# Will this change to a Trainium2 kernel pass its check?

The kernel runs 3 model parts in a row (internvit, dcn, santa) on the 8 cores of one Trainium2 chip. It is written with Tile and Bass and kept as a source tree under src/, which a build step joins into one file. The check builds it, runs it in the instruction-level simulator with the race detector on, and compares the outputs with a reference. The source before the change passes.

## The change

~~~diff
--- a/src/dcn/plan.py
+++ b/src/dcn/plan.py
@@ -3,12 +3,12 @@
 def buffers():
     return [
         Buf("dcn_bc0p1", [128, 2], F32, "load", "dcn_first"),
-        Buf("dcn_xT", [128, 8, 8, 64], BF16, "iv_up0", "dcn_first"),
+        Buf("dcn_xT", [128, 8, 8, 64], BF16, "iv_proj1", "dcn_first"),
         Buf("dcn_own", [128, 2, 8, 64], BF16, "dcn_first", "dcn_first"),
         Buf("dcn_hid1", [128, 2, 8, 64], BF16, "dcn_first", "dcn_deep3"),
-        Buf("dcn_hid1r", [128, 8, 2, 64], BF16, "iv_up0", "dcn_deep2"),
+        Buf("dcn_hid1r", [128, 8, 2, 64], BF16, "iv_proj1", "dcn_deep2"),
         Buf("dcn_x1", [128, 2, 8, 64], BF16, "dcn_first", "dcn_deep3"),
-        Buf("dcn_x1r", [128, 8, 2, 64], BF16, "iv_up0", "dcn_cross1"),
+        Buf("dcn_x1r", [128, 8, 2, 64], BF16, "iv_proj1", "dcn_cross1"),
         Buf("dcn_hid2", [128, 8, 64], BF16, "dcn_deep2", "dcn_deep3"),
         Buf("dcn_x2", [128, 16, 64], BF16, "dcn_cross1", "dcn_join"),
         Buf("dcn_c", [128, 16, 64], BF16, "dcn_cross1", "sa_norm"),
--- a/src/internvit/front.py
+++ b/src/internvit/front.py
@@ -24,32 +24,33 @@
     pairs = norm_in.turn_rows(env, turns)
     qkv.values(env, 0, mms)
     norm_in.spread(env, 1, pairs)
-    units.early_maxima()
     qkv.keys_queries(env, 1, mms)
-    qkv.values(env, 1, mms)
-    return units, mms
-def vectors(env, ring):
-    for page in (0, 1):
-        env.vectors.turn(page, ring)
-    proj.scaled_biases(env)
-    fold.bias(env, ring)
-    fold.gain(env)
-    for half in (0, 1):
-        proj.residual(env, half, ring)
+    units.early_maxima(0)
+    qkv.values(env, 1, mms, lambda: units.early_maxima(1))
+    return units
 def attention(env, units):
     sb = env.sb
     env.stream.enter("iv_attend0", 8)
     units.late_maxima()
-    first = Project(env, 0, units.row)
-    steps = {11: first.project, 12: first.center, 13: first.send}
+    first = Project(env, 0, units.plain)
+    steps = {
+        9: [
+            lambda: env.exchange.scatter(sb["iv_mixr0"][:], sb["iv_mixT"][:, 0]),
+            lambda: env.vectors.turn(0, units.plain),
+            lambda: env.vectors.turn(1, units.plain),
+        ],
+        10: [lambda: proj.scaled_biases(env), lambda: proj.residual(env, 0, units.plain)],
+        11: [lambda: fold.bias(env, units.plain), lambda: fold.gain(env), first.project],
+        12: [first.center],
+        13: [first.send],
+        14: [lambda: proj.residual(env, 1, units.plain)],
+    }
     for k in range(16):
         if k % 4 == 0 and k:
             env.stream.enter(f"iv_attend{k // 4}")
         units.slot(k)
-        if k == 8:
-            env.exchange.scatter(sb["iv_mixr0"][:], sb["iv_mixT"][:, 0])
-        if k in steps:
-            steps[k]()
+        for step in steps.get(k, []):
+            step()
     units.finish()
     env.exchange.scatter(sb["iv_mixr1"][:], sb["iv_mixT"][:, 1])
 
--- a/src/internvit/plan.py
+++ b/src/internvit/plan.py
@@ -45,10 +45,10 @@
     out += halves("iv_tmp", [128, 8, 64], F32, proj, finish)
     out += halves("iv_inv_m", [128, 2, 64], F32, proj, normed)
     out += halves("iv_h2", [128, 8, 64], BF16, proj, down)
-    out += halves("iv_h2all", [128, 8, 8, 64], BF16, ("load", "iv_up0"), up)
+    out += halves("iv_h2all", [128, 8, 8, 64], BF16, ("load", "iv_proj1"), up)
     out += halves("iv_hid", [128, 4, 512], BF16, up, down)
     out += halves("iv_part", [128, 8, 8, 64], BF16, down, ("iv_down1", "dcn_cross1"))
-    out += halves("iv_recv", [128, 8, 512], BF16, ("iv_up0", "iv_up0"), finish)
+    out += halves("iv_recv", [128, 8, 512], BF16, ("iv_proj1", "iv_proj1"), finish)
     out += halves("iv_yT", [128, 8, 64], BF16, finish, ("sa_norm", "sa_norm"))
     out += halves("iv_rows", [64, 1024], BF16, ("sa_norm", "sa_norm"), ("sa_finish", "sa_finish"))
     return out
--- a/src/internvit/qkv.py
+++ b/src/internvit/qkv.py
@@ -21,12 +21,14 @@
         for h in (0, 1):
             rows = slice(64 * h, 64 * h + 64)
             evac.biased(nc, "dve" if h else "act", sb[f"iv_{name}{h}"][0:64, tokens], ps[rows, :], bias[rows, :])
-def values(env, half, ring):
+def values(env, half, ring, between=None):
     nc, sb = env.nc, env.sb
     ps = ring.next([128, 4, 128])
     for i in range(4):
         t = 4 * half + i
         accumulate(nc, ps[:, i, :], [(sb["iv_hT"][:, c, t * 128 : (t + 1) * 128], sb["iv_wv"][:, c, :]) for c in range(CHUNKS)])
+        if between and i == 1:
+            between()
     out = sb["iv_v"][:, 4 * half : 4 * half + 4, :].rearrange("p t (g e) -> p t g e", e=64)
     for h in (0, 1):
         bias = repeat(sb["iv_bv"][:, 64 * h : 64 * h + 64], 1, 4)
--- a/src/internvit/scores.py
+++ b/src/internvit/scores.py
@@ -2,27 +2,28 @@
 from src.common.tokens import CUTS, pick
 from src.internvit.config import SCALE
 UNITS = [(0, 0), (0, 1), (1, 0), (1, 1)]
-AHEAD = 6
+AHEAD = 7
 class Attention:
     def __init__(self, env):
         self.env, self.nc, self.sb = env, env.nc, env.sb
-        self.plain, self.shifted = env.banks.ring(0, 1), env.banks.ring(2, 4)
-        self.mixed, self.row = env.banks.ring(6), env.banks.ring(7)
-        self.scores, self.acc = {}, {}
+        self.plain, self.shifted, self.mixed = env.banks.ring(0, 1), env.banks.ring(2, 4), env.banks.ring(6, 7)
+        self.scores, self.acc, self.rows = {}, {}, {}
     def row_maxima(self, u, i, b):
         half, h = UNITS[u]
         q, k, t = self.sb[f"iv_q{h}"], self.sb[f"iv_k{h}"], 4 * half + i
         ps = self.plain.next([128, 512])
         self.nc.tensor.matmul(ps[:], q[:, t * 128 : (t + 1) * 128], k[:, b * 512 : (b + 1) * 512], start=True, stop=True)
         softmax.row_max(self.nc, self.sb[f"iv_tops{u}"][:, i, b : b + 1], ps[:])
+    def least(self, u):
+        softmax.minus_max(self.nc, self.sb[f"iv_max{UNITS[u][1]}"][:, :, 64:65], self.sb[f"iv_tops{u}"][:])
+    def turn_maxima(self, u):
+        ps = self.rows[u] = self.plain.next([65, 4, 128])
+        for i in range(4):
+            self.nc.tensor.matmul(ps[:, i, :], self.sb[f"iv_max{UNITS[u][1]}"][:, i, :], self.env.consts.identity[:], start=True, stop=True)
     def shift(self, u):
         half, h = UNITS[u]
-        nc, top = self.nc, self.sb[f"iv_max{h}"]
-        softmax.minus_max(nc, top[:, :, 64:65], self.sb[f"iv_tops{u}"][:])
-        ps = self.row.next([65, 4, 128])
-        for i in range(4):
-            nc.tensor.matmul(ps[:, i, :], top[:, i, :], self.env.consts.identity[:], start=True, stop=True)
-        nc.scalar.copy(self.sb[f"iv_q{h}"][64:65, half * 512 : (half + 1) * 512], ps[64:65].rearrange("p i n -> p (i n)"))
+        ps = self.rows.pop(u)
+        self.nc.scalar.copy(self.sb[f"iv_q{h}"][64:65, half * 512 : (half + 1) * 512], ps[64:65].rearrange("p i n -> p (i n)"))
     def shifted_scores(self, slot):
         u, pair = divmod(slot, 4)
         half, h = UNITS[u]
@@ -51,19 +52,27 @@
         for first, n, row in CUTS[half]:
             out = self.sb["iv_mixT"][mine, half, :, first : first + n]
             self.nc.vector.tensor_mul(out, pick(acc[mine, :], half, first, n, row), pick(inv[mine, 0, :], half, first, n, row))
-    def early_maxima(self):
-        for u in (0, 1):
-            for i in range(4):
-                self.row_maxima(u, i, 0)
+    def early_maxima(self, u):
+        for i in range(4):
+            self.row_maxima(u, i, 0)
     def late_maxima(self):
         for i in range(4):
             self.row_maxima(0, i, 1)
+        self.least(0)
+        self.row_maxima(1, 0, 1)
+        self.turn_maxima(0)
         self.shift(0)
-        for i in range(2):
+        for i in (1, 2):
             self.row_maxima(1, i, 1)
         self.shifted_scores(0)
     def slot(self, k):
         self.weights(k)
+        if k % 4 == 2 and k < 14:
+            self.shift(k // 4 + 1)
+        if k % 4 == 1 and k > 4:
+            self.divide(k // 4 - 1)
+        if k % 4 == 1 and k < 13:
+            self.least(k // 4 + 1)
         if k < 15:
             self.shifted_scores(k + 1)
         u, i = divmod(k + AHEAD, 4)
@@ -72,10 +81,8 @@
                 self.row_maxima(u, i, b)
         if k:
             self.gather_values(k - 1)
-        if i == 0 and 1 <= u - 1 < 4:
-            self.shift(u - 1)
-        if k and k % 4 == 0:
-            self.divide(k // 4 - 1)
+        if k % 4 == 1 and k < 13:
+            self.turn_maxima(k // 4 + 1)
     def finish(self):
         self.gather_values(15)
         self.divide(3)
--- a/src/schedule.py
+++ b/src/schedule.py
@@ -22,7 +22,7 @@
 from src.santa import norm as sa_norm
 from src.santa import plan as sa_plan
 from src.santa import weights as sa_weights
-STAGES = ["load", "iv_norm", "iv_attend0", "iv_attend1", "iv_attend2", "iv_proj0", "iv_attend3", "iv_up0", "iv_proj1", "iv_down0"]
+STAGES = ["load", "iv_norm", "iv_attend0", "iv_attend1", "iv_attend2", "iv_proj0", "iv_attend3", "iv_proj1", "iv_up0", "iv_down0"]
 STAGES += ["iv_up1", "iv_finish0", "iv_down1", "dcn_first", "dcn_deep2", "dcn_cross1", "dcn_deep3", "dcn_join"]
 STAGES += ["sa_norm", "sa_up", "sa_down", "sa_finish"]
 LAYOUT = {"y0_0": (64, 1024), "y0_1": (64, 1024), "y1": (64, 2048), "y2": (24, 2048)}
@@ -40,11 +40,8 @@
         stack.enter_context(tc.manual_schedule(engines={ENG.PE, ENG.Activation, ENG.DVE}))
         setup(env)
         with env.exchange.open([sb["iv_mixr0"][:], sb["iv_mixr1"][:], sb["iv_h2all0"][:]], 3, "first"):
-            units, ring = front.keys_and_values(env)
-            front.vectors(env, ring)
-            dcn_first.bias_plus_one(env)
+            units = front.keys_and_values(env)
             front.attention(env, units)
-        env.stream.enter("iv_up0")
         landing = [sb[n][:] for n in ("iv_h2all1", "iv_recv0", "iv_recv1", "dcn_xT", "dcn_hid1r", "dcn_x1r")]
         with env.exchange.open(landing, 6, "second"):
             perceptron(env)
@@ -69,16 +66,18 @@
     env.stream.enter("iv_norm", 8)
 def perceptron(env):
     ring, small = env.banks.ring(0, 1, 2, 3, 4, 5), env.banks.ring(6, 7)
+    env.stream.enter("iv_up0", 4)
     second = front.Project(env, 1, small)
-    mlp.up(env, 0, ring, (0, 1))
     second.project()
+    mlp.up(env, 0, ring, (0,))
+    second.center()
+    mlp.up(env, 0, ring, (1,))
+    second.send()
     mlp.up(env, 0, ring, (2, 3))
-    second.center()
     env.stream.enter("iv_down0")
-    mlp.down(env, 0, ring, range(2))
-    second.send()
-    mlp.down(env, 0, ring, range(2, 8))
+    mlp.down(env, 0, ring)
     send_part(env, 0)
+    dcn_first.bias_plus_one(env)
     env.stream.enter("iv_up1")
     mlp.up(env, 1, ring)
     env.stream.enter("iv_finish0")
~~~

## Review

The change moves stage iv_proj1 before iv_up0, opens buffers at iv_proj1, and merges PSUM rings. src/schedule.py holds the stage order that the change edits. Where are stages entered, buffers placed and exchanges opened in src/schedule.py?

~~~text
$ cat -n src/schedule.py | sed -n '1,80p'
1	from contextlib import ExitStack
2	from src.common import consts, vectors
3	from src.common.arena import Arena
4	from src.common.banks import Banks
5	from src.common.env import Env
6	from src.common.kinds import ENG, PSUM
7	from src.common.tables import LN_EXP
8	from src.common.tokens import CUTS
9	from src.dcn import config as dcn_config
10	from src.dcn import first as dcn_first
11	from src.dcn import output as dcn_output
12	from src.dcn import plan as dcn_plan
13	from src.dcn import rest as dcn_rest
14	from src.dcn import weights as dcn_weights
15	from src.internvit import config as iv_config
16	from src.internvit import finish, front, mlp, qkv
17	from src.internvit import plan as iv_plan
18	from src.internvit import weights as iv_weights
19	from src.santa import config as sa_config
20	from src.santa import finish as sa_finish
21	from src.santa import mlp as sa_mlp
22	from src.santa import norm as sa_norm
23	from src.santa import plan as sa_plan
24	from src.santa import weights as sa_weights
25	STAGES = ["load", "iv_norm", "iv_attend0", "iv_attend1", "iv_attend2", "iv_proj0", "iv_attend3", "iv_up0", "iv_proj1", "iv_down0"]
26	STAGES += ["iv_up1", "iv_finish0", "iv_down1", "dcn_first", "dcn_deep2", "dcn_cross1", "dcn_deep3", "dcn_join"]
27	STAGES += ["sa_norm", "sa_up", "sa_down", "sa_finish"]
28	LAYOUT = {"y0_0": (64, 1024), "y0_1": (64, 1024), "y1": (64, 2048), "y2": (24, 2048)}
29	def run(tc, ins, outs):
30	    with ExitStack() as stack:
31	        pool = stack.enter_context(tc.tile_pool(name="arena", bufs=1))
32	        psum = stack.enter_context(tc.tile_pool(name="banks", bufs=1, space=PSUM))
33	        weights = iv_weights.weights(ins) + dcn_weights.weights(ins) + sa_weights.weights(ins)
34	        bufs = consts.buffers(STAGES[0], STAGES[-1]) + vectors.buffers(STAGES[0], STAGES[-1])
35	        bufs += iv_plan.buffers() + dcn_plan.buffers() + sa_plan.buffers()
36	        bufs += [b for w in weights for b in w.buffers()]
37	        env = Env(tc, ins, outs, Arena(pool, STAGES, bufs), Banks(psum), LAYOUT)
38	        env.stream.add(iv_weights.first_loads(ins), weights)
39	        sb = env.sb
40	        stack.enter_context(tc.manual_schedule(engines={ENG.PE, ENG.Activation, ENG.DVE}))
41	        setup(env)
42	        with env.exchange.open([sb["iv_mixr0"][:], sb["iv_mixr1"][:], sb["iv_h2all0"][:]], 3, "first"):
43	            units, ring = front.keys_and_values(env)
44	            front.vectors(env, ring)
45	            dcn_first.bias_plus_one(env)
46	            front.attention(env, units)
47	        env.stream.enter("iv_up0")
48	        landing = [sb[n][:] for n in ("iv_h2all1", "iv_recv0", "iv_recv1", "dcn_xT", "dcn_hid1r", "dcn_x1r")]
49	        with env.exchange.open(landing, 6, "second"):
50	            perceptron(env)
51	            dcn_columns(env)
52	        env.stream.enter("dcn_deep2")
53	        with env.exchange.open([sb["sa_hall"][:], sb["sa_recv"][:]] + env.outputs.landing("y0_0", "y0_1", "y1", "y2"), 6, "third"):
54	            santa(env, *dcn_tokens(env))
55	def setup(env):
56	    env.tables.use(LN_EXP)
57	    env.stream.enter("load", 8)
58	    iv_weights.early_columns(env)
59	    qkv.prepare(env)
60	    for page, prefix, names in (
61	        (0, "internvit", iv_config.VECTORS),
62	        (0, "dcn", dcn_config.VECTORS),
63	        (1, "dcn", dcn_config.MORE_VECTORS),
64	        (1, "santa", sa_config.VECTORS),
65	    ):
66	        for v in names:
67	            env.vectors.load(page, f"{prefix}_{v}", env.ins[f"{prefix}_{v}"][:], env.nc.gpsimd)
68	    iv_weights.own_rows(env)
69	    env.stream.enter("iv_norm", 8)
70	def perceptron(env):
71	    ring, small = env.banks.ring(0, 1, 2, 3, 4, 5), env.banks.ring(6, 7)
72	    second = front.Project(env, 1, small)
73	    mlp.up(env, 0, ring, (0, 1))
74	    second.project()
75	    mlp.up(env, 0, ring, (2, 3))
76	    second.center()
77	    env.stream.enter("iv_down0")
78	    mlp.down(env, 0, ring, range(2))
79	    second.send()
80	    mlp.down(env, 0, ring, range(2, 8))
~~~

src/schedule.py line 3 imports Arena from src/common/arena.py, likely the memory placement. How does it turn the first and last stage of a buffer into an address and into a lifetime?

~~~text
$ cat -n src/common/arena.py | sed -n '1,51p'
1	from src.common.kinds import size_of
2	ALIGN = 64
3	LIMIT = 207 * 1024
4	class Buf:
5	    def __init__(self, name, shape, dtype, first, last, need=None):
6	        self.name, self.shape, self.dtype, self.first, self.last, self.need = name, list(shape), dtype, first, last, need
7	    def bytes(self):
8	        n = size_of(self.dtype)
9	        for d in self.shape[1:]:
10	            n *= d
11	        return -(-n // ALIGN) * ALIGN
12	class Plan:
13	    def __init__(self, bufs, stages):
14	        self.at = {s: i for i, s in enumerate(stages)}
15	        self.stages = stages
16	        self.placed = []
17	        self.offset, self.born = {}, {}
18	        fixed = [b for b in bufs if b.first is not None]
19	        for b in sorted(fixed, key=lambda b: (-b.bytes(), self.at[b.first], b.name)):
20	            assert self.put(b, self.at[b.first]), f"arena: no room for {b.name}"
21	        for b in bufs:
22	            if b.first is None:
23	                assert any(self.put(b, s) for s in range(self.at[b.need] + 1)), f"arena: no room for weight {b.name}"
24	    def put(self, b, born):
25	        last = self.at[b.last]
26	        assert born <= last, b.name
27	        busy = sorted((o, o + n) for o, n, lo, hi in self.placed if lo <= last and born <= hi)
28	        spot = 0
29	        for start, end in busy:
30	            if spot + b.bytes() <= start:
31	                break
32	            spot = max(spot, end)
33	        if spot + b.bytes() > LIMIT:
34	            return False
35	        self.placed.append((spot, b.bytes(), born, last))
36	        self.offset[b.name], self.born[b.name] = spot, self.stages[born]
37	        return True
38	    def peak(self):
39	        return max(o + n for o, n, _, _ in self.placed)
40	class Arena:
41	    def __init__(self, pool, stages, bufs):
42	        self.pool = pool
43	        self.bufs = {b.name: b for b in bufs}
44	        assert len(self.bufs) == len(bufs), "two buffers of one name"
45	        self.plan = Plan(bufs, stages)
46	        self.tiles = {}
47	    def __getitem__(self, name):
48	        if name not in self.tiles:
49	            b = self.bufs[name]
50	            self.tiles[name] = self.pool.tile(b.shape, b.dtype, name=name, tag=name, offset=self.plan.offset[name])
51	        return self.tiles[name]
~~~

The change gives the attention function of src/internvit/front.py new steps. What did Project, vectors and attention do before the change?

~~~text
$ cat -n src/internvit/front.py | sed -n '1,54p'
1	from src.internvit import fold, norm_in, proj, qkv
2	from src.internvit.scores import Attention
3	class Project:
4	    def __init__(self, env, half, ring):
5	        self.env, self.half, self.ring = env, half, ring
6	    def project(self):
7	        self.env.stream.enter(f"iv_proj{self.half}")
8	        proj.project(self.env, self.half, self.ring)
9	        self.norm = proj.Norm(self.env, self.half, self.ring)
10	    def center(self):
11	        self.norm.center()
12	    def send(self):
13	        self.norm.scale()
14	        sb, half = self.env.sb, self.half
15	        self.env.exchange.gather(sb[f"iv_h2all{half}"][:], sb[f"iv_h2{half}"][:], "R p c t -> S p R c t")
16	def keys_and_values(env):
17	    turns, mms = env.banks.ring(2, 3, 4, 5), env.banks.ring(6, 7)
18	    units = Attention(env)
19	    norm_in.normalize(env, 0)
20	    pairs = norm_in.turn_rows(env, turns)
21	    norm_in.spread(env, 0, pairs)
22	    norm_in.normalize(env, 1)
23	    qkv.keys_queries(env, 0, mms)
24	    pairs = norm_in.turn_rows(env, turns)
25	    qkv.values(env, 0, mms)
26	    norm_in.spread(env, 1, pairs)
27	    units.early_maxima()
28	    qkv.keys_queries(env, 1, mms)
29	    qkv.values(env, 1, mms)
30	    return units, mms
31	def vectors(env, ring):
32	    for page in (0, 1):
33	        env.vectors.turn(page, ring)
34	    proj.scaled_biases(env)
35	    fold.bias(env, ring)
36	    fold.gain(env)
37	    for half in (0, 1):
38	        proj.residual(env, half, ring)
39	def attention(env, units):
40	    sb = env.sb
41	    env.stream.enter("iv_attend0", 8)
42	    units.late_maxima()
43	    first = Project(env, 0, units.row)
44	    steps = {11: first.project, 12: first.center, 13: first.send}
45	    for k in range(16):
46	        if k % 4 == 0 and k:
47	            env.stream.enter(f"iv_attend{k // 4}")
48	        units.slot(k)
49	        if k == 8:
50	            env.exchange.scatter(sb["iv_mixr0"][:], sb["iv_mixT"][:, 0])
51	        if k in steps:
52	            steps[k]()
53	    units.finish()
54	    env.exchange.scatter(sb["iv_mixr1"][:], sb["iv_mixT"][:, 1])
~~~

In src/internvit/plan.py iv_h2all and iv_recv change stage. What first and last stages do the iv buffers have?

~~~text
$ cat -n src/internvit/plan.py | sed -n '1,54p'
1	from src.common.arena import Buf
2	from src.common.kinds import BF16, F32
3	def halves(name, shape, dtype, first, last):
4	    return [Buf(f"{name}{b}", shape, dtype, first[b], last[b]) for b in (0, 1)]
5	def buffers():
6	    out = [
7	        Buf("iv_h", [128, 4, 1024], BF16, "iv_norm", "iv_norm"),
8	        Buf("iv_stats", [128, 8, 2, 6], F32, "iv_norm", "iv_norm"),
9	        Buf("iv_mv", [128, 8, 2], F32, "iv_norm", "iv_norm"),
10	        Buf("iv_rstd", [128, 8, 2], F32, "iv_norm", "iv_norm"),
11	        Buf("iv_hT", [128, 8, 1024], BF16, "iv_norm", "iv_norm"),
12	        Buf("iv_wq", [128, 8, 128], BF16, "load", "iv_norm"),
13	        Buf("iv_wk", [128, 8, 128], BF16, "load", "iv_norm"),
14	        Buf("iv_wv", [128, 8, 128], BF16, "load", "iv_norm"),
15	        Buf("iv_bv", [128, 128], BF16, "load", "iv_norm"),
16	        Buf("iv_early_raw", [128, 18], BF16, "load", "iv_norm"),
17	        Buf("iv_early", [128, 18], F32, "load", "iv_norm"),
18	        Buf("iv_v", [128, 8, 256], BF16, "load", "iv_attend3"),
19	        Buf("iv_mixT", [128, 2, 8, 64], BF16, "iv_attend0", "iv_down0"),
20	        Buf("iv_own", [64, 2, 1024], BF16, "load", "iv_norm"),
21	        Buf("iv_lsb_a", [128, 8], F32, "load", "iv_proj1"),
22	        Buf("iv_lsb_m", [128, 8], F32, "load", "iv_proj1"),
23	        Buf("iv_bm", [128, 8], BF16, "iv_norm", "iv_norm"),
24	        Buf("iv_bup", [128, 4], F32, "iv_norm", "iv_up1"),
25	    ]
26	    out += [Buf(f"iv_tops{u}", [128, 4, 2], F32, "load", "iv_attend3") for u in range(4)]
27	    out += [Buf(f"iv_x{t}", [128, 1024], BF16, "load", "iv_norm") for t in range(8)]
28	    for h in (0, 1):
29	        out += [
30	            Buf(f"iv_q{h}", [128, 1024], BF16, "load", "iv_attend3"),
31	            Buf(f"iv_k{h}", [128, 1024], BF16, "load", "iv_attend3"),
32	            Buf(f"iv_pt{h}", [128, 8, 512], BF16, "iv_attend0", "iv_attend3"),
33	            Buf(f"iv_max{h}", [128, 4, 65], BF16, "load", "iv_attend3"),
34	            Buf(f"iv_inv{h}", [128, 2, 512], F32, "iv_attend0", "iv_attend3"),
35	        ]
36	    proj, up, down, finish = (("iv_proj0", "iv_proj1"), ("iv_up0", "iv_up1"), ("iv_down0", "iv_down1"), ("iv_finish0", "sa_norm"))
37	    normed = ("iv_attend3", "iv_down0")
38	    out += halves("iv_mixr", [128, 8, 64], BF16, ("load", "load"), proj)
39	    out += halves("iv_xb", [128, 8, 64], F32, ("iv_norm", "iv_norm"), normed)
40	    out += halves("iv_xbb", [128, 8, 64], F32, ("iv_norm", "iv_norm"), normed)
41	    out += halves("iv_x1", [128, 8, 64], BF16, proj, normed)
42	    out += halves("iv_x1b", [128, 8, 64], F32, proj, finish)
43	    out += halves("iv_c", [128, 8, 64], BF16, proj, normed)
44	    out += halves("iv_sq", [128, 8, 64], BF16, proj, normed)
45	    out += halves("iv_tmp", [128, 8, 64], F32, proj, finish)
46	    out += halves("iv_inv_m", [128, 2, 64], F32, proj, normed)
47	    out += halves("iv_h2", [128, 8, 64], BF16, proj, down)
48	    out += halves("iv_h2all", [128, 8, 8, 64], BF16, ("load", "iv_up0"), up)
49	    out += halves("iv_hid", [128, 4, 512], BF16, up, down)
50	    out += halves("iv_part", [128, 8, 8, 64], BF16, down, ("iv_down1", "dcn_cross1"))
51	    out += halves("iv_recv", [128, 8, 512], BF16, ("iv_up0", "iv_up0"), finish)
52	    out += halves("iv_yT", [128, 8, 64], BF16, finish, ("sa_norm", "sa_norm"))
53	    out += halves("iv_rows", [64, 1024], BF16, ("sa_norm", "sa_norm"), ("sa_finish", "sa_finish"))
54	    return out
~~~

Plan.put in src/common/arena.py (lines 24 to 37) places a buffer by its stage interval and its size, around those already placed; it does not look at the actual uses. iv_own, iv_bm end at iv_norm. Hazards: late users of expired bytes, rotated PSUM banks, reused iv_max or iv_q row 64. What does src/internvit/proj.py touch in scaled_biases and residual?

~~~text
$ cat -n src/internvit/proj.py | sed -n '1,36p'
1	from src.common.kinds import BF16, repeat
2	from src.common.matmul import accumulate
3	from src.common.norms import ColumnNorm
4	from src.common.tokens import OWN
5	from src.common.transpose import turn
6	from src.internvit.config import CHUNKS, EPS
7	def scaled_biases(env):
8	    nc, sb, vec = env.nc, env.sb, env.vectors
9	    nc.vector.tensor_mul(sb["iv_lsb_a"][:], vec.cols("internvit_ls_a"), vec.cols("internvit_b_o"))
10	    nc.vector.tensor_mul(sb["iv_lsb_m"][:], vec.cols("internvit_ls_m"), vec.cols("internvit_b_down"))
11	def residual(env, half, ring):
12	    nc, sb = env.nc, env.sb
13	    ps = ring.next([128, CHUNKS, OWN], BF16)
14	    for c in range(CHUNKS):
15	        turn(env, ps[:, c, :], sb["iv_own"][:, half, c * 128 : (c + 1) * 128])
16	    nc.vector.tensor_add(sb[f"iv_xb{half}"][:], ps[:], repeat(sb["iv_lsb_a"][:], 2, OWN))
17	    nc.gpsimd.tensor_add(sb[f"iv_xbb{half}"][:], sb[f"iv_xb{half}"][:], repeat(sb["iv_lsb_m"][:], 2, OWN))
18	def project(env, half, ring):
19	    nc, sb, vec = env.nc, env.sb, env.vectors
20	    ps = ring.next([128, CHUNKS, OWN])
21	    for m in range(CHUNKS):
22	        accumulate(nc, ps[:, m, :], [(env.stream.chunk("iv_wo", r)[:, m * 128 : (m + 1) * 128], sb[f"iv_mixr{half}"][:, r, :]) for r in range(8)])
23	    tmp = sb[f"iv_tmp{half}"]
24	    nc.vector.tensor_mul(tmp[:], ps[:], vec.spread("internvit_ls_a", OWN))
25	    nc.vector.tensor_add(sb[f"iv_x1{half}"][:], tmp[:], sb[f"iv_xb{half}"][:])
26	    nc.gpsimd.tensor_add(sb[f"iv_x1b{half}"][:], tmp[:], sb[f"iv_xbb{half}"][:])
27	class Norm:
28	    def __init__(self, env, half, ring):
29	        x1, c, sq, inv, self.h2 = (env.sb[f"iv_{n}{half}"][:] for n in ("x1", "c", "sq", "inv_m", "h2"))
30	        self.columns = ColumnNorm(env, x1, ring.next([128, 2, OWN]), inv, c, sq, EPS)
31	    def center(self):
32	        self.columns.mean()
33	        self.columns.squares()
34	    def scale(self):
35	        self.columns.variance()
36	        self.columns.scale(self.h2)
~~~

fold.bias and fold.gain move from before iv_attend0 to slot 11, while src/internvit/plan.py line 23 ends iv_bm at iv_norm. Which tiles does src/internvit/fold.py read and write?

~~~text
$ cat -n src/internvit/fold.py | sed -n '1,13p'
1	from src.common.matmul import accumulate
2	from src.internvit.config import CHUNKS
3	def bias(env, ring):
4	    nc, sb, vec = env.nc, env.sb, env.vectors
5	    nc.vector.tensor_copy(sb["iv_bm"][:], vec.cols("internvit_b_m"))
6	    ps = ring.next([128, 4])
7	    for m in range(4):
8	        accumulate(nc, ps[:, m : m + 1], [(env.stream.chunk("iv_wup", c)[:, m * 128 : (m + 1) * 128], sb["iv_bm"][:, c : c + 1]) for c in range(CHUNKS)])
9	    nc.vector.tensor_add(sb["iv_bup"][:], ps[:], vec.cols("internvit_b_up"))
10	def gain(env):
11	    for c in range(CHUNKS):
12	        w = env.stream.chunk("iv_wup", c)
13	        env.nc.gpsimd.tensor_scalar_mul(w, w, env.vectors.col("internvit_g_m", c))
~~~

proj.py line 15 reads iv_own and fold.py line 5 writes iv_bm, both ending at iv_norm yet now used at slots 10, 11 and 14. The printed lines put iv_own (4096 bytes, load to iv_norm) at 32768 to 36864, after iv_hT 16384, iv_h2all0 8192 and iv_h 8192; iv_c0, iv_sq0, iv_x10 (1024 each, iv_proj0 to iv_attend3) fit there. Arena passes offset to pool.tile, so bytes can be shared by tiles of unlike tags. The meaning of a tile placed by offset over another decides whether a late user of iv_own deadlocks or reads foreign bytes. Which docs page lines describe pool.tile with offset?

~~~text
$ grep -rnE 'offset=(N|[a-z0-9]+)\)|`offset`|placed tile|same bytes|bytes of (a|an|another) (earlier|older|live)|later tile|waits for users' docs
(library or docs, not printed)
~~~

The grep pointed to docs/trainium-docs/programming-models/02-tile.md lines 48 to 62: tiles with offsets may overlap, and the first write of a tile waits on tiles written earlier there. Does a later access of the earlier tile deadlock, get refused or read foreign bytes?

~~~text
$ cat -n docs/trainium-docs/programming-models/02-tile.md | sed -n '44,76p'
(library or docs, not printed)
~~~

02-tile.md line 48 answers: the first write of a tile waits for the last use of tiles written earlier on its bytes, here iv_own, whose last use moves to slot 14. iv_x10 at 34816 to 35840 is first written at slot 11. Does src/common/norms.py make the tensor engine need iv_x10 before slot 14?

~~~text
$ cat -n src/common/norms.py | sed -n '1,42p'
1	from src.common.kinds import ACT, ALU, BF16, repeat
2	from src.common.tables import LN_EXP
3	def row_stats(nc, stats, mv, x, width=512):
4	    n = x.shape[-1] // width
5	    for j in range(n):
6	        nc.vector.bn_stats(stats[:, j, :], x[:, j * width : (j + 1) * width])
7	    nc.vector.bn_aggr(mv, stats.rearrange("p a b -> p (a b)"))
8	def rstd(env, out, var, eps, scratch):
9	    nc = env.nc
10	    env.tables.use(LN_EXP)
11	    nc.scalar.activation(scratch, var, ACT.Ln, bias=env.consts.eps_for(eps))
12	    nc.scalar.activation(out, scratch, ACT.Exp, scale=-0.5)
13	def center_scale(nc, out, x, mean, inv):
14	    nc.vector.tensor_scalar(out, x, mean, inv, ALU.subtract, ALU.mult)
15	class ColumnNorm:
16	    def __init__(self, env, x, ps, inv, center, square, eps, group=8):
17	        self.env, self.nc, self.x, self.ps, self.inv, self.eps = env, env.nc, x, ps, inv, eps
18	        self.center, self.square = center, square
19	        self.chunks = x.shape[1]
20	        self.groups = [slice(g, g + group) for g in range(0, self.chunks, group)]
21	        self.weights = env.consts.mean[self.chunks * 128][:]
22	    def _mean(self, i, x, chunks):
23	        for c in range(chunks.start, chunks.stop):
24	            self.nc.tensor.matmul(self.ps[:, i, :], self.weights, x[:, c, :], start=c == 0, stop=c == self.chunks - 1)
25	    def mean(self):
26	        for g in self.groups:
27	            self._mean(0, self.x, g)
28	    def squares(self):
29	        for g in self.groups:
30	            mean = repeat(self.ps[:, 0, :], 1, g.stop - g.start)
31	            self.nc.vector.tensor_sub(self.center[:, g, :], self.x[:, g, :], mean)
32	            self.nc.scalar.activation(self.square[:, g, :], self.center[:, g, :], ACT.Square)
33	    def variance(self):
34	        for g in self.groups:
35	            self._mean(1, self.square, g)
36	        rstd(self.env, self.inv[:, 0, :], self.ps[:, 1, :], self.eps, self.inv[:, 1, :])
37	    def gain(self, gain):
38	        for g in self.groups:
39	            self.nc.vector.tensor_mul(self.center[:, g, :], self.center[:, g, :], gain[:, g, :])
40	    def scale(self, out, tokens=slice(None)):
41	        inv = repeat(self.inv[:, 0, tokens], 1, self.chunks)
42	        self.nc.vector.tensor_mul(out, self.center[:, :, tokens], inv)
~~~

Norm mean matmuls of slot 12 run on nc.tensor and read x1 (norms.py line 24), ahead of the slot 14 transposes. The loop closes only if manual order is program order. Which lines of 02-tile.md say how tc.manual_schedule orders engines and reports a cycle?

~~~text
$ grep -rnE 'manual_schedule|Deadlock|program order|order they were' docs/trainium-docs/programming-models/02-tile.md
(library or docs, not printed)
~~~

02-tile.md lines 184 and 206 answer: inside the region, listed engines issue in written order, and an instruction that needs a pool slot which only a later instruction of the same engine frees stops the compile with a deadlock report. The link still unread is the reader of iv_own. Which engine does turn in src/common/transpose.py use?

~~~text
$ cat -n src/common/transpose.py | sed -n '1,3p'
1	def turn(env, out, in_):
2	    n = in_.shape[0]
3	    env.nc.tensor.transpose(out, in_, env.consts.identity[:n, :n])
~~~

transpose.py line 3 answers: turn runs on nc.tensor, so the slot 14 reads of iv_own stand behind the slot 12 mean matmuls on one written order. The iv_x10 write of slot 11 waits for those reads. Left open: iv_bm bytes, weight births, ring 6 and 7 reuse, row 64 of iv_q and iv_max reuse. Does the check report a deadlock?

## Verdict

1. The change moves proj.residual for half 1 to slot 14, after first.project (slot 11) and center (slot 12). proj.py line 15 reads iv_own there, but plan.py line 20 still ends iv_own at iv_norm. Before, both residuals stood ahead of attention.
2. Arena, by arena.py lines 19 to 32: iv_hT 0 to 16384, iv_h2all0 to 24576, iv_h to 32768, iv_own 32768 to 36864. In iv_proj0 to iv_attend3 those bytes are free: iv_pt0, iv_pt1, iv_h2all0, iv_inv0 and iv_inv1 fill 0 to 32768, iv_v starts at 36864, and iv_recv1 begins at iv_proj1. So iv_c0, iv_sq0 and iv_x10 (1024 each) take 32768, 33792 and 34816.
3. By 02-tile.md line 48, the first write of iv_x10 (proj.py line 25, nc.vector, slot 11) waits for the last use of iv_own, now the slot 14 transposes on nc.tensor (transpose.py line 3).
4. schedule.py line 40 fixes the PE order as written. The slot 12 mean matmuls (norms.py line 24) read iv_x10 and precede those transposes. The write waits for the transposes, the transposes stand behind the matmuls, and the matmuls wait for the write: a cycle.
5. Open: the bytes of iv_bm (also ended at iv_norm, used at slot 11), weight births, the merged ring 6 and 7, iv_q row 64 and iv_max reuse. They weigh less, because the cycle likely stops the build first.

Forecast: deadlock.

## The check

~~~text
tile_stack_internvit_dcn_santa.py: 43 modules, 1173 lines
E   concourse.bass_interp.DeadlockException: Deadlock detected!
E   Tile dcn_wc1_14_1120 (needed by I-5471, InstRemoteWaitInc from src/common/stream.py:37) is waiting for a slot of tag 'dcn_wc1_14' (without tag= or offset=, a tile's tag is its name) of pool 'arena' (bufs=1); live tiles on the bytes of that tag's free slots: iv_wo_3_133, iv_wo_4_134, iv_wo_5_135.
E   Tile dcn_wc1_15_1121 (needed by I-5472, InstRemoteWaitInc from src/common/stream.py:37) is waiting for a slot of tag 'dcn_wc1_15' (without tag= or offset=, a tile's tag is its name) of pool 'arena' (bufs=1); live tiles on the bytes of that tag's free slots: iv_wo_5_135, iv_wo_6_136, iv_wo_7_137.
E   Tile dcn_wc1_13_1119 (needed by I-5470, InstRemoteWaitInc from src/common/stream.py:37) is waiting for a slot of tag 'dcn_wc1_13' (without tag= or offset=, a tile's tag is its name) of pool 'arena' (bufs=1); live tiles on the bytes of that tag's free slots: iv_wo_1_131, iv_wo_2_132, iv_wo_3_133.
E   Tile dcn_wd3_3_1383 (needed by I-5489, InstRemoteWaitInc from src/common/stream.py:37) is waiting for a slot of tag 'dcn_wd3_3' (without tag= or offset=, a tile's tag is its name) of pool 'arena' (bufs=1); live tiles on the bytes of that tag's free slots: iv_wup_1_139, iv_wup_2_140, iv_wup_3_141.
E   Tile dcn_wd3_2_1382 (needed by I-5488, InstRemoteWaitInc from src/common/stream.py:37) is waiting for a slot of tag 'dcn_wd3_2' (without tag= or offset=, a tile's tag is its name) of pool 'arena' (bufs=1); live tiles on the bytes of that tag's free slots: iv_wo_7_137, iv_wup_0_138, iv_wup_1_139.
E   Tile dcn_wd3_7_1460 (needed by I-5501, InstRemoteWaitInc from src/common/stream.py:37) is waiting for a slot of tag 'dcn_wd3_7' (without tag= or offset=, a tile's tag is its name) of pool 'arena' (bufs=1); live tiles on the bytes of that tag's free slots: iv_wdown_1_143, iv_wdown_2_144, iv_wdown_3_145.
E   Tile dcn_wd3_6_1459 (needed by I-5500, InstRemoteWaitInc from src/common/stream.py:37) is waiting for a slot of tag 'dcn_wd3_6' (without tag= or offset=, a tile's tag is its name) of pool 'arena' (bufs=1); live tiles on the bytes of that tag's free slots: iv_wdown_0_142, iv_wdown_1_143, iv_wup_3_141.
E   Tile sa_wup_7_1535 (needed by I-5512, InstRemoteWaitInc from src/common/stream.py:37) is waiting for a slot of tag 'sa_wup_7' (without tag= or offset=, a tile's tag is its name) of pool 'arena' (bufs=1); live tiles on the bytes of that tag's free slots: dcn_wc0_0_150, dcn_wc0_1_151.
E   Tile sa_wup_8_1536 (needed by I-5513, InstRemoteWaitInc from src/common/stream.py:37) is waiting for a slot of tag 'sa_wup_8' (without tag= or offset=, a tile's tag is its name) of pool 'arena' (bufs=1); live tiles on the bytes of that tag's free slots: dcn_wc0_1_151.
E   Tile sa_wup_6_1534 (needed by I-5511, InstRemoteWaitInc from src/common/stream.py:37) is waiting for a slot of tag 'sa_wup_6' (without tag= or offset=, a tile's tag is its name) of pool 'arena' (bufs=1); live tiles on the bytes of that tag's free slots: dcn_wc0_0_150.
E   Tile sa_wup_2_1530 (needed by I-5507, InstRemoteWaitInc from src/common/stream.py:37) is waiting for a slot of tag 'sa_wup_2' (without tag= or offset=, a tile's tag is its name) of pool 'arena' (bufs=1); live tiles on the bytes of that tag's free slots: dcn_wd1_0_146, iv_wdown_3_145.
E   Tile sa_wup_4_1532 (needed by I-5509, InstRemoteWaitInc from src/common/stream.py:37) is waiting for a slot of tag 'sa_wup_4' (without tag= or offset=, a tile's tag is its name) of pool 'arena' (bufs=1); live tiles on the bytes of that tag's free slots: dcn_wd1_1_147.
E   Tile sa_wup_3_1531 (needed by I-5508, InstRemoteWaitInc from src/common/stream.py:37) is waiting for a slot of tag 'sa_wup_3' (without tag= or offset=, a tile's tag is its name) of pool 'arena' (bufs=1); live tiles on the bytes of that tag's free slots: dcn_wd1_0_146, dcn_wd1_1_147.
E   Tile sa_wup_13_1709 (needed by I-5522, InstRemoteWaitInc from src/common/stream.py:37) is waiting for a slot of tag 'sa_wup_13' (without tag= or offset=, a tile's tag is its name) of pool 'arena' (bufs=1); live tiles on the bytes of that tag's free slots: dcn_wd2_1_155, dcn_wd2_2_156.
E   Tile sa_wup_14_1710 (needed by I-5523, InstRemoteWaitInc from src/common/stream.py:37) is waiting for a slot of tag 'sa_wup_14' (without tag= or offset=, a tile's tag is its name) of pool 'arena' (bufs=1); live tiles on the bytes of that tag's free slots: dcn_wd2_2_156, dcn_wd2_3_157.
E   Tile sa_wup_15_1711 (needed by I-5524, InstRemoteWaitInc from src/common/stream.py:37) is waiting for a slot of tag 'sa_wup_15' (without tag= or offset=, a tile's tag is its name) of pool 'arena' (bufs=1); live tiles on the bytes of that tag's free slots: dcn_wd2_3_157, dcn_wd2_4_158.
E   Tile sa_wdown_1_1713 (needed by I-5526, InstRemoteWaitInc from src/common/stream.py:37) is waiting for a slot of tag 'sa_wdown_1' (without tag= or offset=, a tile's tag is its name) of pool 'arena' (bufs=1); live tiles on the bytes of that tag's free slots: dcn_wd2_6_160, dcn_wd2_7_161, dcn_wd2_8_162.
E   Tile sa_wdown_4_1716 (needed by I-5529, InstRemoteWaitInc from src/common/stream.py:37) is waiting for a slot of tag 'sa_wdown_4' (without tag= or offset=, a tile's tag is its name) of pool 'arena' (bufs=1); live tiles on the bytes of that tag's free slots: dcn_wd2_12_166, dcn_wd2_13_167, dcn_wd2_14_168.
E   Tile sa_wdown_0_1712 (needed by I-5525, InstRemoteWaitInc from src/common/stream.py:37) is waiting for a slot of tag 'sa_wdown_0' (without tag= or offset=, a tile's tag is its name) of pool 'arena' (bufs=1); live tiles on the bytes of that tag's free slots: dcn_wd2_4_158, dcn_wd2_5_159, dcn_wd2_6_160.
E   Tile sa_wup_12_1708 (needed by I-5521, InstRemoteWaitInc from src/common/stream.py:37) is waiting for a slot of tag 'sa_wup_12' (without tag= or offset=, a tile's tag is its name) of pool 'arena' (bufs=1); live tiles on the bytes of that tag's free slots: dcn_wd2_0_154, dcn_wd2_1_155.
E   Tile sa_wup_11_1707 (needed by I-5520, InstRemoteWaitInc from src/common/stream.py:37) is waiting for a slot of tag 'sa_wup_11' (without tag= or offset=, a tile's tag is its name) of pool 'arena' (bufs=1); live tiles on the bytes of that tag's free slots: dcn_wd2_0_154.
E   Tile sa_wdown_2_1714 (needed by I-5527, InstRemoteWaitInc from src/common/stream.py:37) is waiting for a slot of tag 'sa_wdown_2' (without tag= or offset=, a tile's tag is its name) of pool 'arena' (bufs=1); live tiles on the bytes of that tag's free slots: dcn_wd2_10_164, dcn_wd2_8_162, dcn_wd2_9_163.
E   Tile sa_wdown_3_1715 (needed by I-5528, InstRemoteWaitInc from src/common/stream.py:37) is waiting for a slot of tag 'sa_wdown_3' (without tag= or offset=, a tile's tag is its name) of pool 'arena' (bufs=1); live tiles on the bytes of that tag's free slots: dcn_wd2_10_164, dcn_wd2_11_165, dcn_wd2_12_166.
E   Tile dcn_wc1_12_1118 (needed by I-5469, InstRemoteWaitInc from src/common/stream.py:37) is wa
~~~

## Finding the cause

The build reports a deadlock, as answered, but the printed lines name weight tiles and end at dcn_wc1_12, so the root of the chain is not shown. Which lines of check.log name iv_own, iv_bm, or tiles that stand on their bytes?

~~~text
$ grep -rnE 'iv_own|iv_bm|iv_x1|iv_c0|iv_sq0|iv_pt|iv_tmp|iv_h2' check.log
19759:Core 0 deadlocked waiting for tile slot iv_x10_1032 (space=SB, bytes=131072, tag=Some("iv_x10_arena_95")) in instruction I-1033
22242:I-184:  SP DMACopy out=[sym_ap(iv_x1_120)] in=[sym_ap(internvit_x)] queue=qSPDynamicHW mode=Copy oob_is_err=True cce_op=AluOpType.bypass single_packet=False ant_dge_precooked=True  update:S[stream1]+=16 layer=timed_kernel
28232:E   Tile iv_x10_1032 (needed by I-1033, InstTensorTensor from src/internvit/proj.py:25) is waiting for a slot of tag 'iv_x10' (without tag= or offset=, a tile's tag is its name) of pool 'arena' (bufs=1); live tiles on the bytes of that tag's free slots: iv_own_406.
28233:E   Tile dcn_wd3_4_1404 (needed by I-5494, InstRemoteWaitInc from src/common/stream.py:37) is waiting for a slot of tag 'dcn_wd3_4' (without tag= or offset=, a tile's tag is its name) of pool 'arena' (bufs=1); live tiles on the bytes of that tag's free slots: iv_mixT_803, iv_tmp0_1030, iv_x1b0_1034.
~~~

Line 28232 of check.log shows the root: iv_x10, first written by I-1033 at proj.py line 25, waits while iv_own_406 is live; no line names iv_bm. Which instructions are still unissued on the tensor engine?

~~~text
$ grep -rnE 'deadlocked waiting|I-[0-9]+: +PE .*(iv_x10|iv_own|bank[0-9]x1)' check.log
2:Core 0, ins I-1047, InstMatmult from src/common/norms.py:24 deadlocked waiting for instruction I-1033, InstTensorTensor from src/internvit/proj.py:25 to complete in instruction I-1047
3:Core 0, ins I-1048, InstMatmult from src/common/norms.py:24 deadlocked waiting for instruction I-1033, InstTensorTensor from src/internvit/proj.py:25 to complete in instruction I-1048
4:Core 0, ins I-1048, InstMatmult from src/common/norms.py:24 deadlocked waiting for instruction I-1047, InstMatmult from src/common/norms.py:24 to start in instruction I-1048
5:Core 0, ins I-1049, InstMatmult from src/common/norms.py:24 deadlocked waiting for instruction I-1033, InstTensorTensor from src/internvit/proj.py:25 to complete in instruction I-1049
6:Core 0, ins I-1049, InstMatmult from src/common/norms.py:24 deadlocked waiting for instruction I-1048, InstMatmult from src/common/norms.py:24 to start in instruction I-1049
7:Core 0, ins I-1050, InstMatmult from src/common/norms.py:24 deadlocked waiting for instruction I-1033, InstTensorTensor from src/internvit/proj.py:25 to complete in instruction I-1050
8:Core 0, ins I-1050, InstMatmult from src/common/norms.py:24 deadlocked waiting for instruction I-1049, InstMatmult from src/common/norms.py:24 to start in instruction I-1050
9:Core 0, ins I-1051, InstMatmult from src/common/norms.py:24 deadlocked waiting for instruction I-1033, InstTensorTensor from src/internvit/proj.py:25 to complete in instruction I-1051
10:Core 0, ins I-1051, InstMatmult from src/common/norms.py:24 deadlocked waiting for instruction I-1050, InstMatmult from src/common/norms.py:24 to start in instruction I-1051
11:Core 0, ins I-1052, InstMatmult from src/common/norms.py:24 deadlocked waiting for instruction I-1033, InstTensorTensor from src/internvit/proj.py:25 to complete in instruction I-1052
12:Core 0, ins I-1052, InstMatmult from src/common/norms.py:24 deadlocked waiting for instruction I-1051, InstMatmult from src/common/norms.py:24 to start in instruction I-1052
13:Core 0, ins I-1053, InstMatmult from src/common/norms.py:24 deadlocked waiting for instruction I-1033, InstTensorTensor from src/internvit/proj.py:25 to complete in instruction I-1053
14:Core 0, ins I-1053, InstMatmult from src/common/norms.py:24 deadlocked waiting for instruction I-1052, InstMatmult from src/common/norms.py:24 to start in instruction I-1053
15:Core 0, ins I-1054, InstMatmult from src/common/norms.py:24 deadlocked waiting for instruction I-1033, InstTensorTensor from src/internvit/proj.py:25 to complete in instruction I-1054
16:Core 0, ins I-1054, InstMatmult from src/common/norms.py:24 deadlocked waiting for instruction I-1053, InstMatmult from src/common/norms.py:24 to start in instruction I-1054
17:Core 0, ins I-1055, InstTensorTensor from src/common/norms.py:31 deadlocked waiting for instruction I-1054, InstMatmult from src/common/norms.py:24 to complete in instruction I-1055
[cut]
~~~

Lines 2 to 16 of check.log answer: the norms.py line 24 matmuls I-1047 to I-1054 wait for I-1033, and that listing was cut before any proj.py line 15 transpose. Line 28232 names iv_own_406 as the tile in the way. Does a longer life of iv_own in src/internvit/plan.py let the build and the run pass?

The message names iv_x10: its first write, I-1033 on DVE at proj.py line 25, waits for bytes on which iv_own_406 is live. src/internvit/plan.py ends iv_own at iv_norm, so Arena places iv_x10 (iv_proj0 to iv_attend3) on its bytes. The change set this off with step 14 in front.attention, which runs proj.residual(env, 1, units.plain) after first.project of step 11. The transposes of proj.py line 15 read iv_own there and are its last use. On the tensor engine they stand behind the mean matmuls I-1047 to I-1054 (norms.py line 24, step 12), which wait for I-1033. So the write waits for the transposes, the transposes for the matmuls, and the matmuls for the write. The weight tiles in the message likely wait only behind this cycle.

~~~diff
--- a/src/internvit/plan.py
+++ b/src/internvit/plan.py
@@ -17,7 +17,7 @@
         Buf("iv_early", [128, 18], F32, "load", "iv_norm"),
         Buf("iv_v", [128, 8, 256], BF16, "load", "iv_attend3"),
         Buf("iv_mixT", [128, 2, 8, 64], BF16, "iv_attend0", "iv_down0"),
-        Buf("iv_own", [64, 2, 1024], BF16, "load", "iv_norm"),
+        Buf("iv_own", [64, 2, 1024], BF16, "load", "iv_attend3"),
         Buf("iv_lsb_a", [128, 8], F32, "load", "iv_proj1"),
         Buf("iv_lsb_m", [128, 8], F32, "load", "iv_proj1"),
         Buf("iv_bm", [128, 8], BF16, "iv_norm", "iv_norm"),
~~~

The build likely passes: iv_own keeps 32768 to 36864 through iv_attend3, and iv_c0, iv_sq0 and iv_x10 move to bytes of the dead iv_x tiles from 55296 on. The run likely matches the reference. The remaining doubt is iv_bm, still ended at iv_norm but used at step 11, though no line of check.log names it.

~~~text
tile_stack_internvit_dcn_santa.py: 43 modules, 1173 lines
Relative error of output 0 in the simulator: 3.241e-03
Relative error of output 1 in the simulator: 5.237e-03
Relative error of output 2 in the simulator: 5.907e-03
1 passed
~~~

## Why

The change moves proj.residual for half 1 to step 14 of front.attention, so the transposes of src/internvit/proj.py line 15 read iv_own there, while src/internvit/plan.py still ended iv_own at iv_norm. The arena put iv_x10 on iv_own's bytes, and check.log line 28232 shows its first write, I-1033 (proj.py line 25), waiting with iv_own_406 live. The step 12 mean matmuls (src/common/norms.py line 24) waited for I-1033; the transposes, written after them on the tensor engine (in the manual schedule of src/schedule.py line 40), stood behind them. Ending iv_own at iv_attend3, the patch's one edit, made the check pass and bears this out. Here the build deadlocked with iv_own's last reads written after the matmuls that read iv_x10 on its bytes; it passed with those reads ahead of attention, and with iv_own kept through iv_attend3.

Read before the verdict: src/schedule.py:1-80, src/common/arena.py:1-51, src/internvit/front.py:1-54, src/internvit/plan.py:1-54, src/internvit/proj.py:1-36, src/internvit/fold.py:1-13, docs/trainium-docs/programming-models/02-tile.md:44-76, src/common/norms.py:1-42, src/common/transpose.py:1-3.
